# Will this change to a Trainium2 kernel pass its check?

The kernel runs 3 model parts in a row (w2v, aftf, olmo1) on the 8 cores of one Trainium2 chip. It is written with Tile and Bass and kept as a source tree under src/, which a build step joins into one file. The check builds it, runs it in the instruction-level simulator with the race detector on, and compares the outputs with a reference. The source before the change passes.

## The change

~~~diff
--- a/src/aftf/plan.py
+++ b/src/aftf/plan.py
@@ -24,8 +24,8 @@
     **{f"h2_s{h}": (124 * KB + 512 + 512 * h, (128, 8, 32), BF16, 12, 14) for h in range(2)},
     **{f"h2_d{h}": ((127 + 4 * h) * KB, (128, 8, 256), BF16, 10, 14) for h in range(2)},
     **{f"hid2_{h}": ((155 + 2 * h) * KB, (128, 4, 256), BF16, 14, 14) for h in range(2)},
-    **{f"p2_{h}_s{j}": ((165 + 4 * h + 2 * j) * KB, (128, 8, 128), BF16, 14, 15) for h in range(2) for j in range(2)},
-    **{f"p2_{h}_d{j}": ((173 + 4 * h + 2 * j) * KB, (128, 8, 128), BF16, 10, 15) for h in range(2) for j in range(2)},
+    **{f"p2_{h}_s{j}": ((165 + 8 * h + 2 * j) * KB, (128, 8, 128), BF16, 14, 15) for h in range(2) for j in range(2)},
+    **{f"p2_{h}_d{j}": ((169 + 8 * h + 2 * j) * KB, (128, 8, 128), BF16, 10, 15) for h in range(2) for j in range(2)},
     "y2": (42 * KB, (64, 1024), BF16, 15, 17),
     "bo2": (199 * KB, (64, 1024), BF16, 5, 8),
     "bd2": (201 * KB, (64, 1024), BF16, 5, 15),
--- /dev/null
+++ b/src/common/warm.py
@@ -0,0 +1,9 @@
+from src.common.section import section
+def run(K, n):
+    with section(K, "warm") as s:
+        ident = K.A["ident"]
+        for _ in range(n):
+            step = K.nc.tensor.matmul(K.A.bank(7)[:, 0:128], lhsT=ident[:, :], rhs=ident[:, :], start=True, stop=True)
+        s.pe.tick(step)
+        s.last(s.pe, ident, K.A.pair[3])
+
--- a/src/olmo1/plan.py
+++ b/src/olmo1/plan.py
@@ -1,18 +1,18 @@
 from src.common.types import BF16, F32
 KB = 1024
 GATE_AT = (0, 46, 86, 26)
-DOWN_AT = (70, 78, 181, 143)
+DOWN_AT = (70, 78, 181, 165)
 PLAN = {
-    **{f"gate{i}": (GATE_AT[i] * KB, (128, 2, 8, 256), BF16, (2, 2, 12, 15)[i], 16) for i in range(4)},
-    **{f"upw{i}": (GATE_AT[i] * KB + 8 * KB, (128, 2, 8, 256), BF16, (2, 2, 12, 15)[i], 16) for i in range(4)},
-    **{f"dn{i}": (DOWN_AT[i] * KB, (128, 8, 2, 256), BF16, (13, 13, 14, 14)[i], 17) for i in range(4)},
+    **{f"gate{i}": (GATE_AT[i] * KB, (128, 2, 8, 256), BF16, (2, 2, 12, 15)[i], (15, 16, 16, 16)[i]) for i in range(4)},
+    **{f"upw{i}": (GATE_AT[i] * KB + 8 * KB, (128, 2, 8, 256), BF16, (2, 2, 12, 15)[i], (15, 16, 16, 16)[i]) for i in range(4)},
+    **{f"dn{i}": (DOWN_AT[i] * KB, (128, 8, 2, 256), BF16, (13, 13, 14, 16)[i], 17) for i in range(4)},
     "z3_s": (67 * KB, (128, 16, 32), BF16, 15, 16),
     "z3_d": (135 * KB, (128, 8, 512), BF16, 11, 16),
     "sel": (44 * KB, (32, 224), BF16, 14, 17),
     "sel_f": (45 * KB, (32, 224), F32, 14, 14),
     "res3": (20 * KB, (32, 8, 256), BF16, 16, 17),
     **{f"hid3_s{q}": ((62 + q) * KB, (128, 2, 256), BF16, 16, 17) for q in range(4)},
-    **{f"hid3_d{q}": ((102 + 8 * q) * KB, (128, 8, 512), BF16, 16, 17) for q in range(4)},
+    **{f"hid3_d{q}": ((127, 156, 0, 8)[q] * KB, (128, 8, 512), BF16, 16, 17) for q in range(4)},
     "sg0": (193 * KB, (128, 256), F32, 16, 16),
     "sg1": (194 * KB, (128, 256), F32, 16, 16),
     **{f"y3_{i}": (66 * KB + 512 * i, (128, 256), BF16, 17, 17) for i in range(2)},
--- a/src/schedule.py
+++ b/src/schedule.py
@@ -2,7 +2,7 @@
 from src.aftf import groups as aftf_groups
 from src.aftf import load as aftf_load
 from src.aftf import plan as aftf_plan
-from src.common import arena, consts, exchange, finish, mlp, project, stores
+from src.common import arena, consts, exchange, finish, mlp, project, stores, warm
 from src.common.context import Kernel
 from src.olmo1 import down, gateup
 from src.olmo1 import enter as olmo1_enter
@@ -51,12 +51,14 @@
         project.norm(K, A)
         project.columns(K, A)
         gather(K, "hA_d", "hA_s")
-        attend.steps(K, both, 4)
+        attend.steps(K, both, 5)
         mlp.run(K, A, range(4), loads=olmo1_load.gate_up(K, 0) + olmo1_load.gate_up(K, 1))
-        mlp.run(K, A, downs=range(4), beside=both)
+        mlp.run(K, A, downs=range(4))
         scatter(K, "pA_d0", "pA_s0")
-        mlp.run(K, A, downs=range(4, 8), beside=both)
-        scatter(K, "pA_d1", "pA_s1")
+        mlp.run(K, A, downs=range(4, 8))
+        pA = scatter(K, "pA_d1", "pA_s1", later=True)
+        attend.steps(K, both, 5)
+        pA()
         scatter(K, "mixB_d", "mixB_s")
         aftf_load.cast(K)
         olmo1_load.cast(K)
@@ -70,9 +72,9 @@
         project.columns(K, B)
         x1()
         gather(K, "hB_d", "hB_s")
+        warm.run(K, 40)
         mix.run(K, aftf_load.late(K))
         scatter(K, "mix2_d", "mix2_s")
-        stores.send_stripes(K, a["y0_root"], w2v.A.stripes, a["yA"])
         mlp.run(K, B, range(3))
         project.matmuls(K, P)
         project.norm(K, P)
@@ -80,8 +82,9 @@
         for p in (C, D):
             project.columns(K, p)
             gather(K, p.hd, p.h)
+        stores.send_stripes(K, a["y0_root"], w2v.A.stripes, a["yA"])
         mlp.run(K, B, downs=(0, 1, 2, 3))
-    with exchange.round_of(K, 7, "p2_0_d0", "p2_0_d1", "p2_1_d0", "p2_1_d1", "pB_d0", "pB_d1", "z3_d"):
+    with exchange.round_of(K, 3, "p2_0_d0", "p2_0_d1", "z3_d"):
         mlp.run(K, C, range(4), range(4), loads=olmo1_load.down(K, 0) + olmo1_load.down(K, 1))
         scatter(K, "p2_0_d0", "p2_0_s0")
         mlp.run(K, C, downs=range(4, 8))
@@ -95,20 +98,23 @@
         mlp.run(K, B, downs=(6, 7))
         mlp.run(K, D, downs=range(8))
         z3()
-        for name in ("pB_{}0", "pB_{}1", "p2_1_{}0", "p2_1_{}1"):
-            scatter(K, name.format("d"), name.format("s"))
+    with exchange.round_of(K, 7, "hid3_d0", "hid3_d1", "pB_d0", "pB_d1", "p2_1_d0", "p2_1_d1", "res3"):
         gateup.quarter(K, 0, olmo1_load.gate_up(K, 2) + olmo1_load.gate_up(K, 3))
-        gateup.quarter(K, 1)
+        gather(K, "hid3_d0", "hid3_s0")
+        scatter(K, "pB_d0", "pB_s0")
+        scatter(K, "pB_d1", "pB_s1")
+        gateup.quarter(K, 1, olmo1_load.down(K, 2) + olmo1_load.down(K, 3))
+        gather(K, "hid3_d1", "hid3_s1")
+        scatter(K, "p2_1_d0", "p2_1_s0")
+        scatter(K, "p2_1_d1", "p2_1_s1")
+        scatter(K, "res3", "y2c")
+        down.selector(K)
+    with exchange.round_of(K, 6, "hid3_d2", "hid3_d3", "y0_root", "y1_root", "y2_root0", "y2_root1"):
+        for q in (2, 3):
+            gateup.quarter(K, q)
+            gather(K, f"hid3_d{q}", f"hid3_s{q}")
         finish.run(K, B)
         finish.run(K, D)
-    with exchange.round_of(K, 9, "y0_root", "y1_root", "res3", "hid3_d0", "hid3_d1", "hid3_d2", "hid3_d3", "y2_root0", "y2_root1"):
-        scatter(K, "res3", "y2c")
-        down.selector(K)
-        load_(K, "olmo1_4", olmo1_load.down(K, 2) + olmo1_load.down(K, 3))
-        for q in range(4):
-            if q > 1:
-                gateup.quarter(K, q)
-            gather(K, f"hid3_d{q}", f"hid3_s{q}")
         stores.send_stripes(K, a["y0_root"], w2v.B.stripes, a["yB"])
         stores.send_stripes(K, a["y1_root"], ((0, 1), (256, 1)), a["y2"])
         stores.store(K, 0, a["y0_root"])
@@ -120,6 +126,6 @@
         stores.store(K, 2, a[f"y2_root{i}"], 128 * i)
 def gather(K, dst, src, later=False):
     return exchange.gather(K, K.A[dst][:, :, :], K.A[src][:, :, :], later)
-def scatter(K, dst, src):
-    exchange.scatter(K, K.A[dst][:, :, :], K.A[src][:, :, :])
+def scatter(K, dst, src, later=False):
+    return exchange.scatter(K, K.A[dst][:, :, :], K.A[src][:, :, :], later)
 
~~~

## Review

The diff moves attend.steps, scatters and rounds around in src/schedule.py and gives scatter a later argument. What is the order of sections before the change, and which rounds and loads stand around the first hunks?

~~~text
$ cat -n src/schedule.py | sed -n '1,80p'
1	from src.aftf import enter, mix, near
2	from src.aftf import groups as aftf_groups
3	from src.aftf import load as aftf_load
4	from src.aftf import plan as aftf_plan
5	from src.common import arena, consts, exchange, finish, mlp, project, stores
6	from src.common.context import Kernel
7	from src.olmo1 import down, gateup
8	from src.olmo1 import enter as olmo1_enter
9	from src.olmo1 import load as olmo1_load
10	from src.olmo1 import plan as olmo1_plan
11	from src.w2v import attend, load, qkv
12	from src.w2v import enter as w2v_enter
13	from src.w2v import config as w2v
14	from src.w2v import plan as w2v_plan
15	from src.w2v.groups import GROUP
16	PLAN = {**consts.PLAN, **w2v_plan.PLAN, **aftf_plan.PLAN, **olmo1_plan.PLAN}
17	def run(tc, ins, outs):
18	    nc = tc.nc
19	    with nc.sbuf_tensor("arena", [128, arena.SIZE // 4], arena.F32) as slab:
20	        K = Kernel(tc, ins, outs, arena.Arena(nc, slab, PLAN))
21	        with tc.manual_schedule():
22	            stages(K)
23	def stages(K):
24	    a, load_ = K.A, K.stream.issue
25	    A, B, (C, D), P = GROUP["A"], GROUP["B"], aftf_groups.STRIPES, aftf_groups.PROJECT
26	    load_(K, "first", load.first(K))
27	    K.read_rank()
28	    load.norm_vectors(K)
29	    consts.make(K)
30	    load_(K, "heads", load.entered(K) + load.heads(K) + aftf_load.positions(K) + load.kept(K))
31	    load.other_vectors(K)
32	    with exchange.round_of(K, 6, "h0_1", "mixA_d", "mixB_d", "hA_d", "pA_d0", "pA_d1"):
33	        load.cast(K, 0, 16)
34	        w2v_enter.run(K)
35	        gather(K, "h0_1", "h0_s")
36	        load.biases(K)
37	        load.cast(K, 16, 39)
38	        near.weigh(K)
39	        qkv.run(K, 0)
40	        near.flip(K)
41	        load.residual(K)
42	        qkv.run(K, 1, load.second(K) + aftf_load.early(K))
43	        aftf_load.vectors(K)
44	        olmo1_load.vectors(K)
45	        aftf_load.biases(K)
46	        both = attend.Attend(K, (w2v.A, w2v.B))
47	        attend.steps(K, both, 12)
48	        scatter(K, "mixA_d", "mixA_s")
49	        attend.steps(K, both, 4)
50	        project.matmuls(K, A)
51	        project.norm(K, A)
52	        project.columns(K, A)
53	        gather(K, "hA_d", "hA_s")
54	        attend.steps(K, both, 4)
55	        mlp.run(K, A, range(4), loads=olmo1_load.gate_up(K, 0) + olmo1_load.gate_up(K, 1))
56	        mlp.run(K, A, downs=range(4), beside=both)
57	        scatter(K, "pA_d0", "pA_s0")
58	        mlp.run(K, A, downs=range(4, 8), beside=both)
59	        scatter(K, "pA_d1", "pA_s1")
60	        scatter(K, "mixB_d", "mixB_s")
61	        aftf_load.cast(K)
62	        olmo1_load.cast(K)
63	    with exchange.round_of(K, 6, "x1_d", "hB_d", "mix2_d", "h2_d0", "h2_d1", "y0_root"):
64	        finish.run(K, A, ("stg2", 0))
65	        enter.run(K, a["yA"])
66	        project.matmuls(K, B)
67	        project.columns(K, aftf_groups.ENTER)
68	        x1 = gather(K, "x1_d", "x1_s", later=True)
69	        project.norm(K, B)
70	        project.columns(K, B)
71	        x1()
72	        gather(K, "hB_d", "hB_s")
73	        mix.run(K, aftf_load.late(K))
74	        scatter(K, "mix2_d", "mix2_s")
75	        stores.send_stripes(K, a["y0_root"], w2v.A.stripes, a["yA"])
76	        mlp.run(K, B, range(3))
77	        project.matmuls(K, P)
78	        project.norm(K, P)
79	        mlp.run(K, B, (3,))
80	        for p in (C, D):
~~~

Lines 46-60 show attend.steps at 12, 4 and 4 with beside=both in both down loops of group A; the change makes these 12, 4, 5, 5 without beside. From attend.Attend at line 46 of src/schedule.py: what does each step do, and which banks does it hold?

~~~text
$ cat -n src/w2v/attend.py | sed -n '1,80p'
1	from src.common.section import section
2	from src.common.types import ACTF, ALU, AX
3	from src.w2v.config import BLOCK
4	def units(g, b):
5	    q0, n = g.spans[b]
6	    return [(g, b, e, q0 + 128 * i, 128 * i) for i in range(n // 128) for e in range(2)] + [(g, b, None, q0 + n - 64, n - 64)]
7	def pieces(g, b):
8	    q, end = g.spans[b][0], sum(g.spans[b])
9	    while q < end:
10	        stop = min(end, (q // 256 + 1) * 256)
11	        yield q - g.spans[b][0], q // 256, q % 256 // 32, (stop - q) // 32
12	        q = stop
13	class Attend:
14	    def __init__(self, K, groups):
15	        self.K, self.s, self.i = K, None, 0
16	        self.todo = [u for g in groups for b in range(2) for u in units(g, b)]
17	        self.exps, self.scaled, self.flipped, self.copied, self.mixed = [], [], [], [], []
18	    def into(self, s, flips):
19	        assert len(self.flipped) == len(self.copied) or self.flipped[-1][1] in flips, "transposes wait in a bank that is given up"
20	        self.s, self.flips = s, flips
21	    def ends(self, i):
22	        return 0 <= i < len(self.todo) and (i + 1 == len(self.todo) or self.todo[i + 1][:2] != self.todo[i][:2])
23	    def step(self):
24	        K, s, i, n = self.K, self.s, self.i, len(self.todo)
25	        if 0 <= i - 4 < n:
26	            self.copied.append(copy(K, s, self.todo[i - 4], i - 4, *self.flipped[i - 4]))
27	        if i < n:
28	            self.exps.append(weigh(K, s, self.todo[i], i, self.exps[-2:-1], [m for m, _ in self.flipped[i - 4 : i - 3]]))
29	        if 0 <= i - 3 < n:
30	            n_free = len(self.flips) - 1
31	            bank = self.flips[(i - 3) % len(self.flips)]
32	            self.flipped.append(flip(K, s, i - 3, bank, self.scaled[i - 3], self.copied[-1 - n_free : -n_free or None]))
33	        if 0 <= i - 1 < n:
34	            self.scaled.append(scale(K, s, i - 1, self.exps[i - 1]))
35	        if self.ends(i - 4):
36	            self.mixed.append(mix(K, s, *self.todo[i - 4][:2], self.copied[-2:], self.mixed[-1:]))
37	        self.i += 1
38	def weigh(K, s, unit, i, pair_free, p_free):
39	    nc, a = K.nc, K.A
40	    g, b, e, q0, _ = unit
41	    q, kT, pair, p, att = a["q" + g.name], a["kT"], a.pair[i % 2], a[f"p{i % 4}"], a["att1"]
42	    st = att[:, i, :]
43	    s.pe.wait(*pair_free)
44	    for half in range(2):
45	        c = BLOCK * b + 320 * half
46	        for e1 in (0, 1) if e is None else (e,):
47	            rows = slice(64 * e1, 64 * e1 + 64)
48	            out, cols = (pair[rows, half, 0:320], slice(q0, q0 + 64)) if e is None else (pair[:, half, 0:320], slice(q0, q0 + 128))
49	            step = nc.tensor.matmul(out, lhsT=q[rows, cols], rhs=kT[rows, c : c + 320], start=True, stop=True)
50	    s.dve.wait(s.pe.tick(step))
51	    top = s.dve.tick(nc.vector.tensor_reduce(out=st[:, 0:1], in_=pair[:, :, 0:320], axis=AX.XY, op=ALU.max, negate=True))
52	    s.act.wait(top, *p_free)
53	    out = p[:, :].rearrange("p (h c) -> p h c", h=2)
54	    s.last(s.pe, q, kT)
55	    s.last(s.act, pair, att, p)
56	    return s.act.tick(nc.scalar.activation(out=out, in_=pair[:, :, 0:320], func=ACTF.Exp, bias=st[:, 0:1], scale=1.0, accum_out=st[:, 1:2]))
57	def scale(K, s, i, ready):
58	    nc, p, att = K.nc, K.A[f"p{i % 4}"], K.A["att1"]
59	    st = att[:, i, :]
60	    s.dve.wait(ready)
61	    s.dve.wait(s.dve.tick(nc.vector.reciprocal(st[:, 2:3], st[:, 1:2])))
62	    s.last(s.dve, p, att)
63	    return s.dve.tick(nc.vector.tensor_scalar(out=p[:, :], in0=p[:, :], scalar1=st[:, 2:3], scalar2=None, op0=ALU.mult))
64	def flip(K, s, i, bank, ready, bank_free):
65	    nc, p, ps = K.nc, K.A[f"p{i % 4}"], K.A.half(bank)
66	    s.pe.wait(ready, *bank_free)
67	    for r in range(5):
68	        step = nc.tensor.transpose(ps[:, 128 * r : 128 * r + 128], p[:, 128 * r : 128 * r + 128], K.A["ident"][:, :])
69	    s.last(s.pe, p, K.A["ident"], K.A.pair[bank // 2])
70	    return s.pe.tick(step), bank
71	def copy(K, s, unit, i, ready, bank):
72	    nc, a = K.nc, K.A
73	    _, b, e, _, c = unit
74	    cols = a.half(bank)[:, 0:640].rearrange("p (r t) -> p r t", r=5)
75	    clock, put = (s.dve, nc.vector.tensor_copy) if i % 4 == 3 else (s.act, nc.scalar.copy)
76	    clock.wait(ready)
77	    for e1 in (0, 1) if e is None else (e,):
78	        pT, n = a[f"pT{2 * b + e1}"], 64 if e is None else 128
79	        step = put(pT[:, :, c : c + n], cols[:, :, 64 * e1 : 64 * e1 + 64] if e is None else cols)
80	        s.last(clock, pT, a.pair[bank // 2])
~~~

Lines 14-37 give the step order: a unit is copied four steps after its weigh, and mix follows the copy of the last unit of each block. Line 19 asserts about transposes at a section change. From the attend.steps calls in the diff: what do mix and steps do in the rest of src/w2v/attend.py, and which flips do steps give?

~~~text
$ cat -n src/w2v/attend.py | sed -n '81,115p'
81	    return clock.tick(step)
82	def mix(K, s, g, b, ready, bank_free):
83	    nc, a, n = K.nc, K.A, g.spans[b][1]
84	    out, mixed = a.bank(5)[:, 0:n], a[f"mix{g.name}_s"]
85	    s.pe.wait(*ready, *bank_free)
86	    for r in range(5):
87	        for e in range(2):
88	            rows, pT = slice(64 * e, 64 * e + 64), a[f"pT{2 * b + e}"]
89	            step = nc.tensor.matmul(out[rows, :], lhsT=a["v"][:, 5 * b + r, rows], rhs=pT[:, r, 0:n], start=r == 0, stop=r == 4)
90	            s.last(s.pe, pT, a["v"])
91	    s.dve.wait(s.pe.tick(step))
92	    for c, h, s0, ns in pieces(g, b):
93	        step = nc.vector.tensor_copy(mixed[:, s0 : s0 + ns, 32 * h : 32 * h + 32], out[:, c : c + 32 * ns].rearrange("p (s i) -> p s i", i=32))
94	    s.last(s.dve, mixed, a.pair[2])
95	    return s.dve.tick(step)
96	def steps(K, attend, n):
97	    with section(K, f"attend{attend.i}") as s:
98	        attend.into(s, (4, 6))
99	        for _ in range(n):
100	            attend.step()
~~~

Lines 96-100 give every plain attend section the banks 4 and 6, and lines 25-32 leave one unit flipped but not copied after each section whose last step flips a unit; with counts 12, 4, 5 the step index is 21 and the pending unit is 20-3=17, bank 6 by parity, where the old count of 20 left unit 16 in bank 4. Which banks does mlp.run use between the two sections, and what did beside do?

~~~text
$ cat -n src/common/mlp.py | sed -n '1,75p'
1	from src.common.section import section
2	from src.common.types import ACTF
3	def chunks(T):
4	    n = 8 if 8 * T <= 512 else 4
5	    return [(r, n) for r in range(0, 8, n)]
6	class Banks:
7	    def __init__(self, K, s):
8	        self.K, self.s, self.i, self.emptied = K, s, 0, []
9	    def take(self, n):
10	        self.s.pe.wait(*self.emptied[-2:-1] if self.i > 1 else ())
11	        self.i += 1
12	        return self.K.A.bank(6 + (self.i - 1) % 2)[:, 0:n]
13	    def give(self, mark):
14	        self.emptied.append(mark)
15	        return mark
16	def up(K, s, p, banks, tiles):
17	    nc, a, T = K.nc, K.A, p.T
18	    h, w, hid = a[p.hd], a[p.wup], a[p.hid]
19	    for j in tiles:
20	        for r0, nr in chunks(T):
21	            ps = banks.take(nr * T)
22	            for k in range(8):
23	                cols = h[:, r0 : r0 + nr, T * k : T * k + T]
24	                mm = nc.tensor.matmul(ps, lhsT=w[:, k, 128 * j : 128 * j + 128], rhs=cols, start=k == 0, stop=k == 7)
25	            s.act.wait(s.pe.tick(mm))
26	            b, out = a[p.vec][:, p.bup + j : p.bup + j + 1], hid[:, j, r0 * T : r0 * T + nr * T]
27	            s.last(s.pe, h, w)
28	            s.last(s.act, hid, a[p.vec], a.pair[3])
29	            banks.give(s.act.tick(nc.scalar.activation(out=out, in_=ps, func=ACTF.Gelu_apprx_tanh, bias=b)))
30	            yield
31	def down(K, s, p, banks, tiles):
32	    nc, a, T = K.nc, K.A, p.T
33	    w, hid = a[p.wdn], a[p.hid]
34	    s.pe.wait(*banks.emptied[-1:])
35	    for j in tiles:
36	        for r0, nr in chunks(T):
37	            ps = banks.take(nr * T)
38	            for k in range(4):
39	                mm = nc.tensor.matmul(ps, lhsT=w[:, k, 128 * j : 128 * j + 128], rhs=hid[:, k, r0 * T : r0 * T + nr * T], start=k == 0, stop=k == 3)
40	            e, copy = ((s.dve, nc.vector.tensor_copy), (s.act, nc.scalar.copy))[banks.i % 2]
41	            e.wait(s.pe.tick(mm))
42	            out = a[f"{p.ps}{j // 4}"]
43	            s.last(s.pe, w, hid)
44	            s.last(e, out, a.pair[3])
45	            banks.give(e.tick(copy(out[:, r0 : r0 + nr, T * (j % 4) : T * (j % 4) + T], ps.rearrange("p (s t) -> p s t", t=T))))
46	            yield
47	def run(K, p, ups=(), downs=(), beside=None, loads=()):
48	    a = K.A
49	    with section(K, f"mlp_{p.hid}_{len(ups)}{len(downs)}") as s:
50	        banks = Banks(K, s)
51	        if beside:
52	            beside.into(s, (4,))
53	        for other, steps in ((None, up(K, s, p, banks, ups)), (beside, down(K, s, p, banks, downs))):
54	            for _ in steps:
55	                if banks.i == 1:
56	                    K.stream.put(K, s, loads, (s.pe, 1))
57	                if other:
58	                    other.step()
~~~

Line 12 of src/common/mlp.py takes banks 6 and 7 in turn, so hazard one: unit 17's transposes in bank 6 are overwritten before their copy. Hazard two is moved bytes in both plans, hazard three changed rounds and warm's bank 7. From K.A.half, bank and the PLAN names: how does arena place PSUM views and refuse shared bytes?

~~~text
$ cat -n src/common/arena.py | sed -n '1,70p'
1	from src.common.types import BF16, F32
2	SIZE = 207 * 1024
3	PAIRS = 4
4	def width(shape, dtype):
5	    n = 4 if dtype == F32 else 2
6	    for d in shape[1:]:
7	        n *= d
8	    return n
9	def check(plan):
10	    rows = [(o, o + width(s, t), a, b, n) for n, (o, s, t, a, b) in plan.items()]
11	    for i, (lo, hi, a, b, n) in enumerate(rows):
12	        assert hi <= SIZE and lo % 32 == 0, f"{n} ends at {hi}"
13	        for lo2, hi2, a2, b2, n2 in rows[:i]:
14	            assert hi <= lo2 or hi2 <= lo or b < a2 or b2 < a, f"{n} and {n2} share bytes in stages {max(a, a2)}..{min(b, b2)}"
15	class Arena:
16	    def __init__(self, nc, slab, plan):
17	        check(plan)
18	        base = nc.lookup_mloc(slab).addr
19	        self.t = {n: nc.alloc_sbuf_tensor_at(n, list(s), t, offset=base + o) for n, (o, s, t, _, _) in plan.items()}
20	        for name, shape in (("y0_root", [1280, 1024]), ("y1_root", [512, 1024]), ("y2_root0", [128, 2048]), ("y2_root1", [128, 2048])):
21	            self.t[name] = nc.dram_tensor(name, shape, BF16)
22	        self.pair = [nc.alloc_psum_tensor(f"pair{i}", [128, 2, 512], F32) for i in range(PAIRS)]
23	    def __getitem__(self, name):
24	        return self.t[name]
25	    def bank(self, i):
26	        return self.pair[i // 2][:, i % 2, :]
27	    def half(self, i):
28	        return self.pair[i // 2][:, i % 2, :].bitcast(BF16)
~~~

Lines 22-28 of src/common/arena.py put bank and half on one F32 PSUM tensor, half being a BF16 bitcast, so no allocation guards bank 6; lines 9-14 refuse overlapping bytes in declared stages. For the moved tiles p2_*, dn3 and hid3_d* of the diff: which planned tiles with a last stage of 10 or later lie at or near their bytes?

~~~text
$ grep -rnE '(BF16|F32), .*1[0-9][])]' src
src/olmo1/plan.py:6:    **{f"gate{i}": (GATE_AT[i] * KB, (128, 2, 8, 256), BF16, (2, 2, 12, 15)[i], 16) for i in range(4)},
src/olmo1/plan.py:7:    **{f"upw{i}": (GATE_AT[i] * KB + 8 * KB, (128, 2, 8, 256), BF16, (2, 2, 12, 15)[i], 16) for i in range(4)},
src/olmo1/plan.py:8:    **{f"dn{i}": (DOWN_AT[i] * KB, (128, 8, 2, 256), BF16, (13, 13, 14, 14)[i], 17) for i in range(4)},
src/olmo1/plan.py:9:    "z3_s": (67 * KB, (128, 16, 32), BF16, 15, 16),
src/olmo1/plan.py:10:    "z3_d": (135 * KB, (128, 8, 512), BF16, 11, 16),
src/olmo1/plan.py:11:    "sel": (44 * KB, (32, 224), BF16, 14, 17),
src/olmo1/plan.py:12:    "sel_f": (45 * KB, (32, 224), F32, 14, 14),
src/olmo1/plan.py:13:    "res3": (20 * KB, (32, 8, 256), BF16, 16, 17),
src/olmo1/plan.py:14:    **{f"hid3_s{q}": ((62 + q) * KB, (128, 2, 256), BF16, 16, 17) for q in range(4)},
src/olmo1/plan.py:15:    **{f"hid3_d{q}": ((102 + 8 * q) * KB, (128, 8, 512), BF16, 16, 17) for q in range(4)},
src/olmo1/plan.py:16:    "sg0": (193 * KB, (128, 256), F32, 16, 16),
src/olmo1/plan.py:17:    "sg1": (194 * KB, (128, 256), F32, 16, 16),
src/olmo1/plan.py:18:    **{f"y3_{i}": (66 * KB + 512 * i, (128, 256), BF16, 17, 17) for i in range(2)},
src/olmo1/plan.py:19:    "y2c": (16 * KB, (32, 8, 256), BF16, 15, 17),
src/olmo1/plan.py:20:    "vec3": (197 * KB + 320, (128, 16), F32, 0, 15),
src/common/consts.py:4:    "ident": (203 * KB, (128, 128), BF16, 0, 17),
src/common/consts.py:5:    "power": (203 * KB + 256, (128, 8), F32, 0, 17),
src/common/consts.py:7:    "ones": (204 * KB, (1, 512), BF16, 0, 17),
src/aftf/plan.py:5:    "nearT": (156 * KB + 256, (128, 1280), BF16, 0, 10),
src/aftf/plan.py:6:    "wq2": (22 * KB, (128, 8, 128), BF16, 0, 10),
src/aftf/plan.py:7:    "wk2": (24 * KB, (128, 8, 128), BF16, 0, 10),
src/aftf/plan.py:8:    "wv2": (20 * KB, (128, 8, 128), BF16, 0, 10),
src/aftf/plan.py:9:    "wup2": (26 * KB, (128, 8, 512), BF16, 0, 14),
src/aftf/plan.py:10:    "wdn2": (34 * KB, (128, 4, 1024), BF16, 0, 14),
src/aftf/plan.py:11:    "wo2": (70 * KB, (128, 8, 1024), BF16, 8, 12),
src/aftf/plan.py:12:    "x1_s": (123 * KB + 512, (128, 8, 64), BF16, 8, 10),
src/aftf/plan.py:13:    "x1_d": (135 * KB, (128, 8, 512), BF16, 7, 10),
src/aftf/plan.py:14:    "heT": (62 * KB, (128, 512), BF16, 10, 10),
src/aftf/plan.py:15:    "hvT": (63 * KB, (128, 512), BF16, 10, 10),
src/aftf/plan.py:16:    "sig": (64 * KB, (128, 512), BF16, 10, 10),
src/aftf/plan.py:17:    "heN": (65 * KB, (128, 4, 128), BF16, 10, 10),
src/aftf/plan.py:18:    "hvN": (66 * KB, (128, 4, 128), BF16, 10, 10),
src/aftf/plan.py:19:    "rden": (114 * KB, (128, 512), F32, 10, 10),
src/aftf/plan.py:20:    "mix2_s": (119 * KB, (128, 8, 64), BF16, 10, 12),
src/aftf/plan.py:21:    "mix2_d": (120 * KB, (128, 8, 64), BF16, 10, 12),
src/aftf/plan.py:22:    "xC": (110 * KB, (64, 1024), F32, 8, 15),
src/aftf/plan.py:23:    "zg2": (205 * KB, (64, 1024), BF16, 8, 15),
src/aftf/plan.py:24:    **{f"h2_s{h}": (124 * KB + 512 + 512 * h, (128, 8, 32), BF16, 12, 14) for h in range(2)},
src/aftf/plan.py:25:    **{f"h2_d{h}": ((127 + 4 * h) * KB, (128, 8, 256), BF16, 10, 14) for h in range(2)},
src/aftf/plan.py:26:    **{f"hid2_{h}": ((155 + 2 * h) * KB, (128, 4, 256), BF16, 14, 14) for h in range(2)},
(58 lines in all)
~~~

The list shows declared ends for olmo1 rows and for aftf rows down to line 26 of src/aftf/plan.py, but 58 lines matched and src/w2v/plan.py, named by the import in src/schedule.py line 14, was not shown. Which w2v tiles lie at 127-135, 156-181 or 0-16 KB with a stage shared with the moved tiles?

~~~text
$ cat -n src/w2v/plan.py | sed -n '1,70p'
1	from src.common.types import BF16, F32
2	KB = 1024
3	PLAN = {
4	    **{f"xt{t}": ((46 + 2 * t) * KB, (128, 1024), BF16, 0, 0) for t in range(5)},
5	    "xe1": (56 * KB, (80, 1024), BF16, 0, 0),
6	    "h0_s": (58 * KB, (128, 8, 80), BF16, 0, 1),
7	    "h0_0": (0, (128, 8, 640), BF16, 0, 1),
8	    "h0_1": (10 * KB, (128, 8, 640), BF16, 0, 1),
9	    "wq1": (121 * KB, (128, 8, 128), BF16, 0, 1),
10	    "wk1": (123 * KB, (128, 8, 128), BF16, 0, 1),
11	    "wv1": (125 * KB, (128, 8, 128), BF16, 0, 1),
12	    "vT": (190 * KB, (128, 640), BF16, 1, 1),
13	    "qA": (135 * KB, (128, 512), BF16, 1, 6),
14	    "qB": (136 * KB, (128, 768), BF16, 1, 6),
15	    "kT": (137 * KB + 512, (128, 1280), BF16, 1, 6),
16	    "v": (140 * KB, (128, 10, 128), BF16, 1, 6),
17	    "p0": (142 * KB + 512, (128, 640), BF16, 2, 6),
18	    "p1": (142 * KB + 1792, (128, 640), BF16, 2, 6),
19	    "p2": (142 * KB + 3072, (128, 640), BF16, 2, 6),
20	    "p3": (142 * KB + 4352, (128, 640), BF16, 2, 6),
21	    **{f"pT{i}": ((181 * KB, 147 * KB + 512)[i // 2] + 4480 * (i % 2), (128, 5, 448), BF16, 2, 6) for i in range(4)},
22	    "wo1": (70 * KB, (128, 8, 1024), BF16, 0, 7),
23	    "wup1": (86 * KB, (128, 8, 512), BF16, 0, 9),
24	    "wdn1": (94 * KB, (128, 4, 1024), BF16, 0, 11),
25	    "xA": (102 * KB, (64, 1024), F32, 0, 8),
26	    "xB": (106 * KB, (96, 1024), F32, 0, 13),
27	    "xAb": (110 * KB, (64, 1024), BF16, 0, 1),
28	    "xBb": (112 * KB, (96, 1024), BF16, 0, 1),
29	    "mixA_s": (114 * KB, (128, 8, 64), BF16, 2, 4),
30	    "mixA_d": (115 * KB, (128, 8, 64), BF16, 0, 4),
31	    "mixB_s": (116 * KB, (128, 8, 96), BF16, 3, 7),
32	    "mixB_d": (117 * KB + 512, (128, 8, 96), BF16, 0, 7),
33	    "hA_s": (121 * KB, (128, 8, 64), BF16, 4, 6),
34	    "hB_s": (122 * KB, (128, 8, 96), BF16, 7, 9),
35	    "hA_d": (127 * KB, (128, 8, 512), BF16, 0, 6),
36	    "hB_d": (143 * KB, (128, 8, 768), BF16, 7, 9),
37	    "hidA": (159 * KB, (128, 4, 512), BF16, 6, 6),
38	    "hidB": (159 * KB, (128, 4, 768), BF16, 9, 11),
39	    **{f"pA_s{h}": (165 * KB + 4096 * h, (128, 8, 256), BF16, 6, 8) for h in range(2)},
40	    **{f"pA_d{h}": (173 * KB + 4096 * h, (128, 8, 256), BF16, 0, 8) for h in range(2)},
41	    **{f"pB_s{h}": (181 * KB + 6144 * h, (128, 8, 384), BF16, 11, 13) for h in range(2)},
42	    **{f"pB_d{h}": (143 * KB + 6144 * h, (128, 8, 384), BF16, 11, 13) for h in range(2)},
43	    "yA": (193 * KB, (64, 1024), BF16, 8, 10),
44	    "yB": (195 * KB, (96, 1024), BF16, 13, 14),
45	    "vec1_b": (199 * KB, (128, 40), BF16, 0, 1),
46	    "vec1": (197 * KB, (128, 40), F32, 0, 13),
47	    "bo1": (66 * KB, (96, 1024), BF16, 0, 1),
48	    "bd1": (68 * KB, (96, 1024), BF16, 0, 13),
49	    "st1": (62 * KB + 512, (128, 6, 16), F32, 0, 1),
50	    "stg1": (197 * KB + 768, (128, 2, 16), F32, 4, 13),
51	    "att1": (63 * KB, (128, 20, 4), F32, 2, 6),
52	    "zg": (64 * KB, (96, 1024), BF16, 4, 7),
53	}
~~~

No w2v row shares both bytes and a stage with the moved tiles: hidB (159-165 KB) overlaps hid3_d1 in bytes but ends at stage 11, before stage 16, and pB_d ends at 155 KB. Line 51 gives att1 20 rows, so 20 units likely, making unit 17 real. Regarding the diff's scatter with later=True and rounds of 3, 7 and 6: what do exchange.scatter's later argument, counts and round edges do in src/common/exchange.py?

~~~text
$ cat -n src/common/exchange.py | sed -n '1,75p'
1	from contextlib import contextmanager
2	from concourse import mybir
3	from concourse.replica_groups import get_cc_xor_peer_info
4	from src.common.section import whole
5	from src.common.types import CORES, GROUPS
6	@contextmanager
7	def round_of(K, transfers, *filled):
8	    outs = [whole(K.A[n]) for n in filled]
9	    with K.tc.collective(replica_groups=GROUPS, shared_outs=outs, sems=transfers) as cc:
10	        K.round = (cc, iter(cc.sems))
11	        yield
12	        assert next(K.round[1], None) is None, "the round has transfers left"
13	def send(K, dst, src, later, **how):
14	    cc, sems = K.round
15	    arrived = next(sems)
16	    with K.nc.named_scope("send_" + src.tensor.name):
17	        inc = cc.remote_dma_broadcast_einops(dst, src, remote_sem=arrived, **how)
18	        if later:
19	            return lambda: cc.wait_inc(arrived, inc, acquire=[dst], block_collective=True)
20	        cc.wait_inc(arrived, inc, acquire=[dst])
21	def gather(K, dst, src, later=False):
22	    flat = src if len(src.shape) == 2 else src.rearrange("p k t -> p (k t)")
23	    return send(K, dst, flat, later, repeat="R p c -> S p R c")
24	def scatter(K, dst, src, later=False):
25	    return send(K, dst, src, later, rearrange="R p S c -> S p R c")
26	def to_root(K, dst, parts):
27	    cc, sems = K.round
28	    arrived = next(sems)
29	    for place, src in parts(0):
30	        K.nc.gpsimd.dma_start(out=place, in_=src)
31	    for arm in K.tc.SwitchCoreId([mybir.EngineType.Pool], n=128):
32	        rank = arm.logical % CORES
33	        if rank:
34	            peer = get_cc_xor_peer_info(arm.logical, rank)
35	            for place, src in parts(rank):
36	                cc.remote_dma(place, src, remote_sem=arrived, pid=peer.peer_pid, routing_id=peer.peer_routing_id, dma_engine_mask=peer.peer_dma_mask)
37	        else:
38	            masks = [get_cc_xor_peer_info(arm.logical + r, r).peer_dma_mask for r in range(1, CORES)]
39	            cc.wait_entry_barrier(synchronizes=[whole(dst)])
40	            cc.wait_inc(arrived, len(parts(0)) * sum(m.bit_count() for m in masks), acquire=[whole(dst)])
~~~

Lines 13-25 show later returning the wait unrun, and line 12 asserts that a round's count is used up; 3, 7 and 6 agree with the named destinations of the diff. From the section import in src/common/mlp.py and src/w2v/attend.py: how does src/common/section.py order one section's bank writes and marks against a later section's waits?

~~~text
$ cat -n src/common/section.py | sed -n '1,75p'
1	from contextlib import contextmanager
2	ENGINES = ("tensor", "scalar", "vector", "gpsimd")
3	def whole(t):
4	    return t[tuple(slice(None) for _ in t.shape)]
5	class Clock:
6	    def __init__(self, section, engine, sem):
7	        self.section, self.engine, self.sem, self.n, self.seen = section, engine, sem, 0, {}
8	    def tick(self, step):
9	        step.then_inc(self.sem, 1)
10	        self.n += 1
11	        return self, self.n
12	    def wait(self, *marks):
13	        for clock, n in marks:
14	            if clock.section is self.section and self.seen.get(clock, 0) < n:
15	                self.seen[clock] = n
16	                self.engine.wait_ge(clock.sem, n)
17	class Section:
18	    def __init__(self, nc, sems, done):
19	        self.done, self.at_end, self.loads = done, {}, {}
20	        self.sp = Clock(self, nc.sync, None)
21	        self.clocks = [Clock(self, getattr(nc, e), sem) for e, sem in zip(ENGINES, sems)]
22	        self.pe, self.act, self.dve, self.pool = self.clocks
23	    def free(self, mark, *tensors):
24	        self.done.setdefault((mark[0].sem, mark[1]), []).extend(map(whole, tensors))
25	    def last(self, clock, *tensors):
26	        for t in tensors:
27	            self.at_end[clock, t.name] = t
28	    def close(self):
29	        for (clock, _), t in self.at_end.items():
30	            self.free((clock, clock.n), t)
31	        for c in self.clocks:
32	            if c.n:
33	                self.done.setdefault((c.sem, c.n), [])
34	@contextmanager
35	def section(K, name):
36	    done = {}
37	    with K.nc.named_scope(name), K.tc.tile_critical(name=name, done=done):
38	        s = Section(K.nc, K.sems, done)
39	        yield s
40	        s.close()
~~~

Line 14 drops waits on marks of an older section, so the copy's own wait on unit 17's ready mark is skipped, while tile_critical at line 37 likely orders sections by the touched tensors; bank 6 keeps group A's F32 sums. Read as BF16 by line 28 of the arena, low halves of F32 are arbitrary bits. Do the libraries name a check for non-finite values?

~~~text
$ grep -rnE 'isfinite|isnan|[Nn]on-?finite|require_finite|uninit|stale|has_nan|check_nan' lib/concourse
(library or docs, not printed)
~~~

The grep found require_finite in lib/concourse/default_simulator.py line 239 and a sim_require_finite default of true in bass2jax.py line 3060, so non-finite values are likely refused in simulation. For the unit index in attend.py line 6 and the diff's new quarter loads: what are the spans that fix the number of units, and where are quarter, hid3_d, dn and stream loads used?

~~~text
$ grep -rnE 'spans|BLOCK|Group\(|def quarter|olmo1_load\.|stream\.(put|issue)|hid3_|"dn|\{q\}|gateup\.' src
src/olmo1/down.py:15:            hid, dn, c = a[f"hid3_d{j // 2}"], a[f"dn{j // 2}"], 256 * (j % 2) + 128 * i
src/olmo1/gateup.py:3:def quarter(K, q, loads=()):
src/olmo1/gateup.py:5:    z, hid = a["z3_d"], a[f"hid3_s{q}"]
src/olmo1/gateup.py:6:    names = (f"gate{q}", f"upw{q}")
src/olmo1/gateup.py:7:    with section(K, f"gateup{q}") as s:
src/olmo1/gateup.py:16:                    K.stream.put(K, s, loads, full)
src/olmo1/plan.py:8:    **{f"dn{i}": (DOWN_AT[i] * KB, (128, 8, 2, 256), BF16, (13, 13, 14, 14)[i], 17) for i in range(4)},
src/olmo1/plan.py:14:    **{f"hid3_s{q}": ((62 + q) * KB, (128, 2, 256), BF16, 16, 17) for q in range(4)},
src/olmo1/plan.py:15:    **{f"hid3_d{q}": ((102 + 8 * q) * KB, (128, 8, 512), BF16, 16, 17) for q in range(4)},
src/olmo1/load.py:9:        t = K.A[f"{w}{q}"]
src/olmo1/load.py:15:    t, src = K.A[f"dn{q}"], K.ins["olmo1_w_down"][:, :].rearrange("(r j p) n -> p r j n", r=8, j=8)
src/schedule.py:24:    a, load_ = K.A, K.stream.issue
src/schedule.py:44:        olmo1_load.vectors(K)
src/schedule.py:55:        mlp.run(K, A, range(4), loads=olmo1_load.gate_up(K, 0) + olmo1_load.gate_up(K, 1))
src/schedule.py:62:        olmo1_load.cast(K)
src/schedule.py:85:        mlp.run(K, C, range(4), range(4), loads=olmo1_load.down(K, 0) + olmo1_load.down(K, 1))
src/schedule.py:100:        gateup.quarter(K, 0, olmo1_load.gate_up(K, 2) + olmo1_load.gate_up(K, 3))
src/schedule.py:101:        gateup.quarter(K, 1)
src/schedule.py:104:    with exchange.round_of(K, 9, "y0_root", "y1_root", "res3", "hid3_d0", "hid3_d1", "hid3_d2", "hid3_d3", "y2_root0", "y2_root1"):
src/schedule.py:107:        load_(K, "olmo1_4", olmo1_load.down(K, 2) + olmo1_load.down(K, 3))
src/schedule.py:110:                gateup.quarter(K, q)
src/schedule.py:111:            gather(K, f"hid3_d{q}", f"hid3_s{q}")
src/common/mlp.py:56:                    K.stream.put(K, s, loads, (s.pe, 1))
src/aftf/mix.py:33:        K.stream.put(K, s, loads, full)
src/w2v/config.py:4:BLOCK, BLOCKS, TOKENS = 640, 2, 1280
src/w2v/config.py:10:    spans: tuple
src/w2v/config.py:17:A = Group("A", ((1, 2), (513, 2)), ((0, 320), (320, 192)))
src/w2v/config.py:18:B = Group("B", ((0, 2), (512, 2), (1024, 1)), ((0, 320), (320, 448)))
src/w2v/enter.py:4:from src.w2v.config import BLOCK, EPS
src/w2v/enter.py:22:            empty(K, s, (s.act, s.dve)[k % 2], a["h0_0"][:, k, :], a.half(k)[:, 0:BLOCK], k, (s.pe, full))
src/w2v/attend.py:3:from src.w2v.config import BLOCK
src/w2v/attend.py:5:    q0, n = g.spans[b]
src/w2v/attend.py:8:    q, end = g.spans[b][0], sum(g.spans[b])
src/w2v/attend.py:11:        yield q - g.spans[b][0], q // 256, q % 256 // 32, (stop - q) // 32
src/w2v/attend.py:45:        c = BLOCK * b + 320 * half
src/w2v/attend.py:83:    nc, a, n = K.nc, K.A, g.spans[b][1]
src/w2v/qkv.py:3:from src.w2v.config import BLOCK
src/w2v/qkv.py:15:        K.stream.put(K, s, loads, vT)
src/w2v/qkv.py:16:        biased(K, s, kT, BLOCK * b, a.pair[1], BK, s.pe.tick(columns(K, a.pair[1], "wk1", b)))
~~~

Spans of 320, 192, 320 and 448 give 5+3+5+7=20 units by line 6 of attend.py, so unit 17 is real, in B's second block, and 5+5 sections reach 26, past 20+4. Still open is dn3 at 165-173 KB over p2_0_s and p2_0_d. In the unseen part of src/schedule.py, is the half C result finished before the quarter that now loads dn3?

~~~text
$ cat -n src/schedule.py | sed -n '80,126p'
80	        for p in (C, D):
81	            project.columns(K, p)
82	            gather(K, p.hd, p.h)
83	        mlp.run(K, B, downs=(0, 1, 2, 3))
84	    with exchange.round_of(K, 7, "p2_0_d0", "p2_0_d1", "p2_1_d0", "p2_1_d1", "pB_d0", "pB_d1", "z3_d"):
85	        mlp.run(K, C, range(4), range(4), loads=olmo1_load.down(K, 0) + olmo1_load.down(K, 1))
86	        scatter(K, "p2_0_d0", "p2_0_s0")
87	        mlp.run(K, C, downs=range(4, 8))
88	        scatter(K, "p2_0_d1", "p2_0_s1")
89	        mlp.run(K, D, range(4))
90	        finish.run(K, C, ("stg2", 2))
91	        olmo1_enter.run(K, a["y2"])
92	        mlp.run(K, B, downs=(4, 5))
93	        olmo1_enter.columns(K)
94	        z3 = gather(K, "z3_d", "z3_s", later=True)
95	        mlp.run(K, B, downs=(6, 7))
96	        mlp.run(K, D, downs=range(8))
97	        z3()
98	        for name in ("pB_{}0", "pB_{}1", "p2_1_{}0", "p2_1_{}1"):
99	            scatter(K, name.format("d"), name.format("s"))
100	        gateup.quarter(K, 0, olmo1_load.gate_up(K, 2) + olmo1_load.gate_up(K, 3))
101	        gateup.quarter(K, 1)
102	        finish.run(K, B)
103	        finish.run(K, D)
104	    with exchange.round_of(K, 9, "y0_root", "y1_root", "res3", "hid3_d0", "hid3_d1", "hid3_d2", "hid3_d3", "y2_root0", "y2_root1"):
105	        scatter(K, "res3", "y2c")
106	        down.selector(K)
107	        load_(K, "olmo1_4", olmo1_load.down(K, 2) + olmo1_load.down(K, 3))
108	        for q in range(4):
109	            if q > 1:
110	                gateup.quarter(K, q)
111	            gather(K, f"hid3_d{q}", f"hid3_s{q}")
112	        stores.send_stripes(K, a["y0_root"], w2v.B.stripes, a["yB"])
113	        stores.send_stripes(K, a["y1_root"], ((0, 1), (256, 1)), a["y2"])
114	        stores.store(K, 0, a["y0_root"])
115	        stores.store(K, 1, a["y1_root"])
116	        for i in range(2):
117	            down.run(K, i)
118	            stores.send_columns(K, a[f"y2_root{i}"], a[f"y3_{i}"])
119	    for i in range(2):
120	        stores.store(K, 2, a[f"y2_root{i}"], 128 * i)
121	def gather(K, dst, src, later=False):
122	    return exchange.gather(K, K.A[dst][:, :, :], K.A[src][:, :, :], later)
123	def scatter(K, dst, src):
124	    exchange.scatter(K, K.A[dst][:, :, :], K.A[src][:, :, :])
~~~

Lines 85-90 of src/schedule.py finish C, the reader of the p2_0 tiles, before quarter 1, so dn3's bytes come later in program order; ordering by Tile was not read. The hazard in bank 6 fires on the read lines: unit 17 waits uncopied while group A's mlp writes bank 6. Does the check stop at non-finite values, as the bitcast makes likely, or elsewhere?

## Verdict

1. The third attend.steps goes from 4 to 5, and beside=both gives way to a fourth section of 5 after group A's mlp.
2. src/w2v/config.py lines 17-18 give 5+3+5+7=20 units. After 12+4+5=21 steps the last step has i=20 and flips unit 17, without copying it (attend.py lines 25-32). Its bank is (4, 6)[17 % 2]=6.
3. Before, 20 steps left unit 16 in bank 4, which mlp.py line 12 never takes, and beside copied it.
4. Now Banks.take gives 6 and 7 in turn, so group A's up and down overwrite bank 6. The assert at attend.py line 19 accepts bank 6, since the new section also flips into (4, 6). Line 14 of section.py skips the old mark; Tile likely orders the sections by pair[3], so no race is expected there.
5. The act copy of unit 17 reads bank 6 through arena.py line 28 as BF16, but F32 sums lie there. Low halves are arbitrary bits, about one in 256 with an all-ones exponent, so NaN or inf enters pT2 and mix B. In bass2jax.py line 3060 sim_require_finite defaults to true.
6. Bytes: no printed row conflicts with the moved tiles by stage; C is finished at line 90 before dn3 is loaded. Round counts 3, 7 and 6 match the diff.
7. Open: the load queue inside gateup.quarter, warm's use of bank 7 under Tile, and finish moved past a round edge. These weigh less.

Forecast: NaN or inf.

## The check

~~~text
tile_stack_w2v_aftf_olmo1.py: 36 modules, 1163 lines
E   concourse.bass_interp.WorkerFailure: Worker process crashed during simulation: 1 (exit code 1), 2 (exit code 1), 3 (exit code 1), 4 (exit code 1), 5 (exit code 1), 6 (exit code 1), 7 (exit code 1), 8 (exit code 1)
E   Worker 1 raised bass_rust.NonfiniteError: pair3 has 166 nan elements, 0.20263671875000003%
E   caused by RuntimeError: in instruction I-1331: OpDebugInfo(OpDebugInfoData { op_name: None, tensorizer_id: None, filename: Some("tile_stack_w2v_aftf_olmo1.py"), lineno: Some(822), bass_funcname: Some("w2v_attend__copy"), kernel_name: Some("test_tile_stack_w2v_aftf_olmo1:timed_kernel/attend21"), 
E   (The other workers' errors are in this exception's `raised`, and on stderr.)
1 failed
~~~

## Finding the cause

The check did stop at a non-finite value: pair3 held 166 nan elements in w2v_attend__copy under attend21, the fourth attention section, as worked out for unit 17 in bank 6. From the changed hunk in src/schedule.py: how do the counts and calls between the third and fourth attention sections now stand, and what else touches PSUM there?

~~~text
$ cat -n src/schedule.py | sed -n '44,80p'
44	        olmo1_load.vectors(K)
45	        aftf_load.biases(K)
46	        both = attend.Attend(K, (w2v.A, w2v.B))
47	        attend.steps(K, both, 12)
48	        scatter(K, "mixA_d", "mixA_s")
49	        attend.steps(K, both, 4)
50	        project.matmuls(K, A)
51	        project.norm(K, A)
52	        project.columns(K, A)
53	        gather(K, "hA_d", "hA_s")
54	        attend.steps(K, both, 5)
55	        mlp.run(K, A, range(4), loads=olmo1_load.gate_up(K, 0) + olmo1_load.gate_up(K, 1))
56	        mlp.run(K, A, downs=range(4))
57	        scatter(K, "pA_d0", "pA_s0")
58	        mlp.run(K, A, downs=range(4, 8))
59	        pA = scatter(K, "pA_d1", "pA_s1", later=True)
60	        attend.steps(K, both, 5)
61	        pA()
62	        scatter(K, "mixB_d", "mixB_s")
63	        aftf_load.cast(K)
64	        olmo1_load.cast(K)
65	    with exchange.round_of(K, 6, "x1_d", "hB_d", "mix2_d", "h2_d0", "h2_d1", "y0_root"):
66	        finish.run(K, A, ("stg2", 0))
67	        enter.run(K, a["yA"])
68	        project.matmuls(K, B)
69	        project.columns(K, aftf_groups.ENTER)
70	        x1 = gather(K, "x1_d", "x1_s", later=True)
71	        project.norm(K, B)
72	        project.columns(K, B)
73	        x1()
74	        gather(K, "hB_d", "hB_s")
75	        warm.run(K, 40)
76	        mix.run(K, aftf_load.late(K))
77	        scatter(K, "mix2_d", "mix2_s")
78	        mlp.run(K, B, range(3))
79	        project.matmuls(K, P)
80	        project.norm(K, P)
~~~

The failure of worker 1 names pair3 in attend21, which is what unit 17 in bank 6 predicts, while the other seven workers' errors are not in the printed summary. From that summary: do the errors in check.log name the same tensor, element count, section and instruction on each worker, or is there a second cause beside the first?

~~~text
$ grep -rnE 'NonfiniteError|in instruction|RaceCondition|SemaphoreRace|potentially conflicting|uninitialized' check.log
17:RuntimeError: in instruction I-1331: OpDebugInfo(OpDebugInfoData { op_name: None, tensorizer_id: None, filename: Some("tile_stack_w2v_aftf_olmo1.py"), lineno: Some(822), bass_funcname: Some("w2v_attend__copy"), kernel_name: Some("test_tile_stack_w2v_aftf_olmo1:timed_kernel/attend21
33:bass_rust.NonfiniteError: pair3 has 159 nan elements, 0.194091796875%
35:RuntimeError: in instruction I-1331: OpDebugInfo(OpDebugInfoData { op_name: None, tensorizer_id: None, filename: Some("tile_stack_w2v_aftf_olmo1.py"), lineno: Some(822), bass_funcname: Some("w2v_attend__copy"), kernel_name: Some("test_tile_stack_w2v_aftf_olmo1:timed_kernel/attend21
51:bass_rust.NonfiniteError: pair3 has 200 nan elements, 0.244140625%
53:RuntimeError: in instruction I-1331: OpDebugInfo(OpDebugInfoData { op_name: None, tensorizer_id: None, filename: Some("tile_stack_w2v_aftf_olmo1.py"), lineno: Some(822), bass_funcname: Some("w2v_attend__copy"), kernel_name: Some("test_tile_stack_w2v_aftf_olmo1:timed_kernel/attend21
69:bass_rust.NonfiniteError: pair3 has 152 nan elements, 0.185546875%
71:RuntimeError: in instruction I-1331: OpDebugInfo(OpDebugInfoData { op_name: None, tensorizer_id: None, filename: Some("tile_stack_w2v_aftf_olmo1.py"), lineno: Some(822), bass_funcname: Some("w2v_attend__copy"), kernel_name: Some("test_tile_stack_w2v_aftf_olmo1:timed_kernel/attend21
87:bass_rust.NonfiniteError: pair3 has 156 nan elements, 0.1904296875%
89:RuntimeError: in instruction I-1331: OpDebugInfo(OpDebugInfoData { op_name: None, tensorizer_id: None, filename: Some("tile_stack_w2v_aftf_olmo1.py"), lineno: Some(822), bass_funcname: Some("w2v_attend__copy"), kernel_name: Some("test_tile_stack_w2v_aftf_olmo1:timed_kernel/attend21
105:bass_rust.NonfiniteError: pair3 has 150 nan elements, 0.18310546875%
107:RuntimeError: in instruction I-1331: OpDebugInfo(OpDebugInfoData { op_name: None, tensorizer_id: None, filename: Some("tile_stack_w2v_aftf_olmo1.py"), lineno: Some(822), bass_funcname: Some("w2v_attend__copy"), kernel_name: Some("test_tile_stack_w2v_aftf_olmo1:timed_kernel/attend2
123:bass_rust.NonfiniteError: pair3 has 166 nan elements, 0.20263671875000003%
125:RuntimeError: in instruction I-1331: OpDebugInfo(OpDebugInfoData { op_name: None, tensorizer_id: None, filename: Some("tile_stack_w2v_aftf_olmo1.py"), lineno: Some(822), bass_funcname: Some("w2v_attend__copy"), kernel_name: Some("test_tile_stack_w2v_aftf_olmo1:timed_kernel/attend2
141:bass_rust.NonfiniteError: pair3 has 134 nan elements, 0.16357421875%
[cut]
~~~

The log shows NonfiniteError on pair3, and each printed instruction is I-1331 in w2v_attend__copy; section names printed whole read attend21. Lines 54-60 of src/schedule.py put group A's mlp between the flip and that copy, and no second error kind stands in the printed part. Does an even step count before the mlp, which leaves the pending unit in bank 4, let the kernel pass?

NonfiniteError names pair3 in w2v_attend__copy under attend21. The change raised the third attention section from 4 to 5 steps (src/schedule.py line 54), so it ends at step index 21. Its last step has i=20 and flips unit 17 into (4, 6)[17 % 2], bank 6, the first bank of pair3; the copy of unit 17 is left to the section at line 60. Between them lie lines 55-58, group A's mlp, whose Banks.take (src/common/mlp.py line 12) hands its matmuls banks 6 and 7 in turn. The late copy then reads F32 sums through the BF16 bitcast of src/common/arena.py line 28, and their low halves include NaN patterns. Before the change the count was 20, leaving unit 16 in bank 4. The assert in Attend.into tests the later section's banks, not those used between.

~~~diff
--- a/src/schedule.py
+++ b/src/schedule.py
@@ -51,7 +51,7 @@
         project.norm(K, A)
         project.columns(K, A)
         gather(K, "hA_d", "hA_s")
-        attend.steps(K, both, 5)
+        attend.steps(K, both, 4)
         mlp.run(K, A, range(4), loads=olmo1_load.gate_up(K, 0) + olmo1_load.gate_up(K, 1))
         mlp.run(K, A, downs=range(4))
         scatter(K, "pA_d0", "pA_s0")
~~~

The third section ends at index 20 with unit 16 pending in bank 4, which group A's mlp does not take. The fourth runs steps 20 to 24, and step 23 copies and mixes the last of 20 units. The NaN should go away; the check likely passes, though the changed rounds and dn loads have not yet run.

~~~text
tile_stack_w2v_aftf_olmo1.py: 36 modules, 1163 lines
Relative error of output 0 in the simulator: 3.564e-03
Relative error of output 1 in the simulator: 4.761e-03
Relative error of output 2 in the simulator: 5.763e-03
1 passed
~~~

## Why

With counts 12, 4 and 5 in src/schedule.py, the last step before group A's mlp has i=20 and flips unit 17 into bank 6, part of pair3; its copy is left to the fourth section. In src/common/mlp.py, Banks.take gives the matmuls banks 6 and 7, so the mlp overwrites the transposes. The copy in attend21 then reads F32 sums as BF16, and the run stopped there with NonfiniteError on pair3. Changing that 5 to 4 alone, which leaves unit 16 in bank 4, made the check pass. The patch moved the pending unit and its bank together; the code, not the runs alone, singles out the bank.

In these runs, a unit pending across group A's up tiles failed when it lay in bank 6, which the mlp also takes, and held when it lay in bank 4.

Read before the verdict: src/schedule.py:1-80, src/w2v/attend.py:1-80, src/w2v/attend.py:81-115, src/common/mlp.py:1-75, src/common/arena.py:1-70, src/w2v/plan.py:1-70, src/common/exchange.py:1-75, src/common/section.py:1-75, src/schedule.py:80-126.
